# Will this change to a Trainium2 kernel pass its check?

The kernel runs 3 model parts in a row (ast, sdxl, stablelm) on the 8 cores of one Trainium2 chip. It is written with Tile and Bass and kept as a source tree under src/, which a build step joins into one file. The check builds it, runs it in the instruction-level simulator with the race detector on, and compares the outputs with a reference. The source before the change passes.

## The change

~~~diff
--- a/src/ast/attention.py
+++ b/src/ast/attention.py
@@ -3,10 +3,12 @@
 from src.common.mlp import Norm, share
 from src.common.qkv import GROUPS, Split, kqv
 from src.common.residual import project
-def qkv(k, p, i, x, pieces, filler):
+def qkv(k, p, i, x, pieces, filler, after_share=None):
     cols = p.cols
-    norm = Norm(CHUNKS, EPS, lambda c: cols.get(("g_a", i), c), lambda c: cols.get(("b_a", i), c), on_act=2, groups=GROUPS)
-    share(k, p, norm, x, pieces, filler, buffer=p.hTq)
+    g, b = (lambda c, key=key: p.early.get((key, i), c) for key in ("g_a", "b_a"))
+    share(k, p, Norm(CHUNKS, EPS, g, b, on_act=2, groups=GROUPS), x, pieces, filler, buffer=p.hTq)
+    if after_share:
+        after_share()
     k.warm(5, k.arena.banks[5])
     for tally, mark in p.h_ready:
         tally.wait(k.nc.tensor, mark)
@@ -17,7 +19,7 @@
     k.loaded(f"b_o{i}", nc.vector)
     m = k.dve.tick(nc.vector.tensor_tensor(p.xb[:, :WIDTH], p.x[:, :WIDTH], p.wide_of("b_o", i), op=ALU.add))
     tally, mark = p.got["mix"]
-    k.stream.window((60, 61)[i], (tally, mark))
+    k.stream.window((40, 38)[i], (tally, mark))
     tally.wait(nc.tensor, mark)
     return project(k, p, f"ast{i}_o", p.mix_in, CHUNKS, PIECES, k.arena.banks[0:2], m)
 
--- a/src/ast/layer.py
+++ b/src/ast/layer.py
@@ -5,27 +5,35 @@
 from src.common.consts import clear_qk, zero_row
 from src.common.dims import CORES, OWN
 from src.sdxl import memory
-def run(k, p, warm, constants, sdxl):
+def run(k, p, warm, more_loads, stages, sdxl):
     nc = k.nc
-    clear_qk(k, p.Q, p.K, p.V)
     loaded = k.loaded("x", nc.vector)
     pieces = [(0, 384, *loaded), (384, WIDTH, *loaded)]
-    k.warm(14, k.arena.banks[5])
-    p.cols.turn(k.arena.banks[0])
+    k.warm(8, k.arena.banks[5])
+    p.early.turn(k.arena.banks[0])
+    def first_steps():
+        p.cols.turn(k.arena.banks[6])
+        clear_qk(k, p.Q, p.K, p.V)
+        p.x_mark = k.dve.tick(nc.vector.tensor_copy(p.x[:, :WIDTH], p.x_in[:]))
     for i in range(LAYERS):
         x = p.x_in if i == 0 else p.x
         p.ones = zero_row(k, p.Q) if i else 0
-        qkv(k, p, i, x, pieces, warm)
         if i == 0:
-            p.x_mark = k.dve.tick(nc.vector.tensor_copy(p.x[:, :WIDTH], p.x_in[:]))
+            qkv(k, p, i, x, pieces, warm, first_steps)
+        else:
+            qkv(k, p, i, x, pieces, lambda: (memory.turn(k, sdxl), k.warm(5, k.arena.banks[5])))
         v_bias = lambda u, i=i: p.cols.by_layer("b_v", i, u // 2)
-        attend(k, p, HEADS, window=(31, 31)[i], before=constants if i == 1 else None, v_bias=v_bias)
+        attend(k, p, HEADS, window=(31, 31)[i], v_bias=v_bias)
         if i == 0:
-            p.more_loads()
+            more_loads()
         pieces = out(k, p, i)
         if i == 1:
             sdxl.load_wide(k, ("b_o",))
-        pieces = mlp(k, p, i, pieces, i == LAYERS - 1, warm, (lambda: memory.send(k, sdxl)) if i == 1 else None)
+        if i == 0:
+            pieces = mlp(k, p, i, pieces, False, warm)
+        else:
+            between = {4 * (n + 1): stage for n, stage in enumerate(stages)}
+            pieces = mlp(k, p, i, pieces, True, lambda: memory.keys_values(k, sdxl), lambda: memory.send(k, sdxl), between)
     return pieces
 def gather(k, p, y0_all):
     k.dve.wait(k.nc.gpsimd, p.x_mark)
--- a/src/ast/mlp.py
+++ b/src/ast/mlp.py
@@ -1,7 +1,7 @@
 from src.ast.config import CHUNKS, EPS, OWN_BLOCKS, PIECES
 from src.common.dims import ALU, OWN
 from src.common.mlp import Mlp, Norm, biased, hidden, share
-def mlp(k, p, i, pieces, last, filler, after_share=None):
+def mlp(k, p, i, pieces, last, filler, after_share=None, between={}):
     cols = p.cols
     norm = Norm(CHUNKS, EPS, lambda c: cols.get(("g_m", i), c), lambda c: cols.get(("b_m", i), c), on_act=2, groups=(((0,), None), ((1,), "pair")))
     c = Mlp(
@@ -19,7 +19,7 @@
     if after_share:
         after_share()
     xb_mark = biased(k, p, c)
-    hidden(k, p, c)
+    hidden(k, p, c, between)
     sibling(k, p, i)
     return own(k, p, i, xb_mark, p.y0 if last else p.x)
 def product(k, p, i, group, bank, at, cols, stop):
--- a/src/ast/plan.py
+++ b/src/ast/plan.py
@@ -5,15 +5,19 @@
 from src.common.dims import BF16, DIE, F32, HEAD, OWN, P, UNIT
 from src.common.stream import Entry, Side, rows
 from src.common.tally import Slot
-COLUMN_KEYS = ("g_a", "b_a", "g_m", "b_m", "b_up")
+EARLY_KEYS = ("g_a", "b_a")
+COLUMN_KEYS = ("g_m", "b_m", "b_up")
 WIDE_KEYS = ("b_o", "b_down")
 OWN_HEADS = HEADS.units * HEAD
+def early_columns(k):
+    parts = [(key, k.ins[f"ast_{key}"].rearrange("l n -> (l n)")) for key in EARLY_KEYS]
+    return Columns(k, "ast_early", KEPT + KEPT_PLAN["cols"][0], parts, SHARED + SHARED_PLAN["scratch"][0])
 def columns(k):
     parts = [(key, k.ins[f"ast_{key}"].rearrange("l n -> (l n)")) for key in COLUMN_KEYS]
     b_k, b_q, b_v = (k.ins[f"ast_b_{key}"] for key in "kqv")
     parts.append(("b_kq", [(0, 0, b_k[:, 0:P]), (2, 0, b_k[:, P:]), (2, HEAD, b_q[:, :HEAD]), (4, 0, b_q[:, HEAD:])]))
     parts.append(("b_v", [(0, 0, b_v[:, 0:P]), (2, 0, b_v[:, P:]), (2, HEAD, b_v[:, :HEAD])]))
-    return Columns(k, "ast", KEPT + KEPT_PLAN["cols"][0], parts, SHARED + SHARED_PLAN["scratch"][0])
+    return Columns(k, "ast", KEPT + KEPT_PLAN["cols"][0] + 96, parts, SHARED + SHARED_PLAN["scratch"][0] + 256)
 def weights(k):
     out = []
     for i in range(LAYERS):
@@ -47,7 +51,7 @@
         self.part = a.shared("ast_part", [OWN, WIDTH], BF16)
         self.sums_in = a.shared("ast_sums", [OWN, WIDTH], BF16)
         self.got = {}
-        self.cols = columns(k)
+        self.early, self.cols = early_columns(k), columns(k)
     def wide_of(self, key, layer, cols=WIDTH):
         return self.wide[:, WIDE_KEYS.index(key) * 2 + layer, :cols]
     def load_wide(self, k, i, keys=WIDE_KEYS):
--- a/src/common/mlp.py
+++ b/src/common/mlp.py
@@ -33,7 +33,7 @@
 def biased(k, p, c):
     k.loaded(c.wide[0], k.nc.vector)
     return k.dve.tick(k.nc.vector.tensor_tensor(p.xb[:, : c.width], p.x[:, : c.width], c.wide[1], op=ALU.add))
-def hidden(k, p, c):
+def hidden(k, p, c, between={}):
     nc, banks = k.nc, k.arena.banks
     unit = 0
     k.warm(5, banks[5])
@@ -49,6 +49,8 @@
         n = len(slots)
         cols = slice(slots[0] * OWN, (slots[-1] + 1) * OWN)
         for m in range(c.blocks):
+            if unit in between:
+                between[unit]()
             out = p.hid[:, m, cols]
             for i, name in enumerate(names):
                 bank = banks[(len(names) * unit + i) % 6]
--- a/src/schedule.py
+++ b/src/schedule.py
@@ -22,10 +22,11 @@
     a = ast_plan.Plan(k)
     s = sdxl_plan.Plan(k, a)
     q = lm_plan.Plan(k, s)
-    with section(k, "ast"):
+    with section(k, "ast_sdxl", apart=(y0_all,), late=lambda: hand_over(k, y0_all, "y0", ranks=(0,))):
         k.stream.add(stream_order(k, a, s, q))
+        k.stream.window(9)
+        a.early.load(nc.scalar)
         a.cols.load(nc.scalar)
-        k.stream.window(17)
         q.load_table(k)
         k.start_warm()
         identity(k)
@@ -33,23 +34,16 @@
         memory.constants(k, s)
         def warm():
             k.warm(10, k.arena.banks[5])
-        def constants():
-            memory.turn(k, s)
-            s.cols.turn(k.arena.banks[5])
-            lm_plan.constants(k, q, *k.arena.banks[4:6])
-            memory.keys_values(k, s)
         def more_loads():
             s.cols.load(nc.sync)
             q.cols.load(nc.sync)
             q.load_angles(k)
-        a.more_loads = more_loads
-        pieces = ast.run(k, a, warm, constants, s)
-    with section(k, "sdxl_attention", apart=(y0_all,), late=lambda: hand_over(k, y0_all, "y0", ranks=(0,))):
-        pieces = sdxl.attention(k, s, a.y0, pieces, a.x_mark, lambda: ast.gather(k, a, y0_all))
+        stages = [lambda: s.cols.turn(k.arena.banks[6]), *lm_plan.constants(k, q, *k.arena.banks[6:8])]
+        pieces = ast.run(k, a, warm, more_loads, stages, s)
+        sdxl.attention(k, s, a.y0, pieces, a.x_mark, lambda: ast.gather(k, a, y0_all))
     store(tc, outs[0], y0_all)
-    with section(k, "sdxl"):
-        pieces = sdxl.rest(k, s, pieces, lambda: lm.clear(k, q))
-    with section(k, "lm_norm", apart=(y1_all,), late=lambda: hand_over(k, y1_all, "y1", ranks=(0,), eng=nc.sync)):
+    with section(k, "sdxl_lm", apart=(y1_all,), late=lambda: hand_over(k, y1_all, "y1", ranks=(0,), eng=nc.sync)):
+        pieces = sdxl.rest(k, s, a.y0, lambda: lm.clear(k, q))
         lm.norm(k, q, pieces)
         sdxl.gather(k, s, y1_all)
     store(tc, outs[1], y1_all)
--- a/src/sdxl/layer.py
+++ b/src/sdxl/layer.py
@@ -12,11 +12,10 @@
     qkv(k, p, y0, pieces)
     gather()
     attend(k, p, HEADS, window=39, before=lambda: memory.spread_values(k, p), gelu=False)
+def rest(k, p, y0, after_share):
     p.load_wide(k, ("b_co", "b_down"))
     memory.clear_q2(k, p)
-    return out(k, p, y0)
-def rest(k, p, pieces, after_share):
-    return mlp(k, p, cross(k, p, pieces), after_share)
+    return mlp(k, p, cross(k, p, out(k, p, y0)), after_share)
 def gather(k, p, y1_all):
     k.dve.wait(k.nc.gpsimd, p.x_mark)
     k.exchange.send("y1", lambda me, to: [(p.y1[:, :], y1_all[me * OWN : (me + 1) * OWN, :])] if to == 0 else [])
--- a/src/sdxl/plan.py
+++ b/src/sdxl/plan.py
@@ -57,7 +57,7 @@
         return self.wide[:, WIDE_KEYS.index(key), :]
     def columns(self, k):
         parts = [(key, k.ins[f"sdxl_{key}"][:]) for key in COLUMN_KEYS]
-        return Columns(k, "sdxl", KEPT + KEPT_PLAN["cols"][0] + 480, parts, SHARED + SHARED_PLAN["scratch"][0] + 256)
+        return Columns(k, "sdxl", KEPT + KEPT_PLAN["cols"][0] + 480, parts, SHARED + SHARED_PLAN["scratch"][0] + 512)
     def memory_items(self, k):
         return [
             Side("mem", lambda: k.side("mem", self.mem[:], k.ins["sdxl_mem"][:, :]), 4096),
--- a/src/sdxl/self_attention.py
+++ b/src/sdxl/self_attention.py
@@ -29,7 +29,7 @@
     k.dve.tick(nc.vector.tensor_tensor(p.xb[:, :WRAP], y0[:, :], bias[:, :WRAP], op=ALU.add))
     m = k.dve.tick(nc.vector.tensor_tensor(p.xb[:, WRAP:], y0[:, : WIDTH - WRAP], bias[:, WRAP:], op=ALU.add))
     tally, mark = p.got["mix"]
-    k.stream.window(39, (tally, mark))
+    k.stream.window(52, (tally, mark))
     tally.wait(nc.tensor, mark)
     ex.sent("y0").wait(nc.vector, ex.sent("y0").at)
     return project(k, p, "sdxl_o", p.mix_in, CHUNKS, PIECES, k.arena.banks[0:4], m)
--- a/src/stablelm/plan.py
+++ b/src/stablelm/plan.py
@@ -44,12 +44,12 @@
         self.y = a.shared("lm_y", [P, 3, OWN_COLS], BF16)
         self.nmb, self.recs = a.kept("nmb", [P, 4, 4], BF16, tag="lm_nmb"), sdxl.maxima[2]
         self.rows = [k.nc.dram_tensor(f"y2_{t}", [n, WIDTH], BF16) for t, (_, n) in enumerate(BLOCKS)]
-        scratch = SHARED + SHARED_PLAN["scratch"][0] + 768
+        scratch = SHARED + SHARED_PLAN["scratch"][0] + 1024
         self.angles = a.put("lm_angles", [P, 2, 3, ROTARY], BF16, scratch)
         self.anglesT = a.put("lm_anglesT", [32, 2, POSITIONS], BF16, scratch + 192)
     def columns(self, k):
         parts = [(key, k.ins[f"stablelm_{key}"][:]) for key in COLUMN_KEYS]
-        return Columns(k, "lm", KEPT + KEPT_PLAN["cols"][0] + 832, parts, SHARED + SHARED_PLAN["scratch"][0] + 512)
+        return Columns(k, "lm", KEPT + KEPT_PLAN["cols"][0] + 832, parts, SHARED + SHARED_PLAN["scratch"][0] + 768)
     def load_angles(self, k):
         queue = k.nc.sync
         for i, key in enumerate(("cos", "sin")):
@@ -62,38 +62,37 @@
         k.loads["lm_table"].tick(k.nc.gpsimd.dma_start(out=self.tables[:], in_=table[:]), 16)
 def constants(k, p, bank_a, bank_b):
     nc, pool = k.nc, nc_pool(k)
-    p.cols.turn(bank_a)
-    first = p.cols.first["b_a"]
-    p.shift_mark = k.dve.tick(nc.vector.tensor_copy(p.shift[:], p.cols.cols[:, first : first + CHUNKS]))
-    k.loaded("lm_angles", nc.tensor)
-    k.loaded("lm_table", nc.tensor)
-    for i in range(2):
-        bank = bank_b
-        bank.claim(nc.tensor)
-        out = bank.ap.bitcast(BF16)
+    def columns():
+        p.cols.turn(bank_b)
+        first = p.cols.first["b_a"]
+        p.shift_mark = k.dve.tick(nc.vector.tensor_copy(p.shift[:], p.cols.cols[:, first : first + CHUNKS]))
+        k.dve.wait(nc.vector, k.dve.tick(nc.vector.memset(p.anglesT[:], 1.0)))
+        pool(lambda: nc.gpsimd.memset(p.masks[:], 0.0))
+        for i, sign in ((0, 1), (1, -1)):
+            pool(
+                lambda: nc.gpsimd.affine_select(
+                    out=p.masks[:, i], in_=p.masks[:, i], pattern=[[-sign, P]], compare_op=ALU.is_ge, fill=NEVER, base=0, channel_multiplier=sign
+                )
+            )
+    def turn(i):
+        k.loaded("lm_angles", nc.tensor)
+        bank_a.claim(nc.tensor)
+        out = bank_a.ap.bitcast(BF16)
         for c in range(3):
             n = min(P, POSITIONS - c * P)
             ins = nc.tensor.transpose(out[:ROTARY, c * P : c * P + n], p.angles[:n, i, c, :], k.ident[:n, :n])
         k.pe.wait(nc.vector, k.pe.tick(ins))
-        if i == 0:
-            m = k.dve.tick(nc.vector.memset(p.anglesT[:], 1.0))
-            k.dve.wait(nc.vector, m)
-        m = k.dve.tick(nc.vector.tensor_copy(p.anglesT[:ROTARY, i, :], out[:ROTARY, :POSITIONS]))
-        bank.give(k.dve)
-        k.dve.wait(nc.tensor, m)
-        bank = bank_a
-        bank.claim(nc.tensor)
-        ins = nc.tensor.matmul(bank.ap[:, :POSITIONS], lhsT=p.tables[:32, P:], rhs=p.anglesT[:, i, :], start=True, stop=True)
+        p.turned_mark = k.dve.tick(nc.vector.tensor_copy(p.anglesT[:ROTARY, i, :], out[:ROTARY, :POSITIONS]))
+        bank_a.give(k.dve)
+    def spread(i):
+        k.loaded("lm_table", nc.tensor)
+        k.dve.wait(nc.tensor, p.turned_mark)
+        bank_b.claim(nc.tensor)
+        ins = nc.tensor.matmul(bank_b.ap[:, :POSITIONS], lhsT=p.tables[:32, P:], rhs=p.anglesT[:, i, :], start=True, stop=True)
         k.pe.wait(nc.vector, k.pe.tick(ins))
-        k.dve.tick(nc.vector.tensor_copy((p.cos, p.sin)[i][:, :POSITIONS], bank.ap[:, :POSITIONS]))
-        bank.give(k.dve)
-    pool(lambda: nc.gpsimd.memset(p.masks[:], 0.0))
-    for i, sign in ((0, 1), (1, -1)):
-        pool(
-            lambda: nc.gpsimd.affine_select(
-                out=p.masks[:, i], in_=p.masks[:, i], pattern=[[-sign, P]], compare_op=ALU.is_ge, fill=NEVER, base=0, channel_multiplier=sign
-            )
-        )
+        k.dve.tick(nc.vector.tensor_copy((p.cos, p.sin)[i][:, :POSITIONS], bank_b.ap[:, :POSITIONS]))
+        bank_b.give(k.dve)
+    return [columns, lambda: turn(0), lambda: (spread(0), turn(1)), lambda: spread(1)]
 def nc_pool(k):
     def run(emit):
         k.pool.wait(k.nc.gpsimd, k.pool.at)
~~~

## Review

The change moves column tables, splits constants into stages and merges sections. Which files does src/ hold and how are they named, so that the sides of each moved access can be located?

~~~text
$ wc -l src/*
     1 src/NAME
    22 src/ast/attention.py
     8 src/ast/config.py
    33 src/ast/layer.py
    62 src/ast/mlp.py
    61 src/ast/plan.py
   206 src/build.py
   111 src/common/arena.py
   160 src/common/attend.py
    14 src/common/chip.py
    67 src/common/consts.py
    39 src/common/core.py
    16 src/common/dims.py
    81 src/common/exchange.py
    37 src/common/heads.py
    87 src/common/mlp.py
    74 src/common/norm.py
    11 src/common/proj.py
    85 src/common/qkv.py
    20 src/common/residual.py
    26 src/common/section.py
    86 src/common/stream.py
    26 src/common/tally.py
    35 src/main.py
    69 src/schedule.py
    10 src/sdxl/config.py
   141 src/sdxl/cross_attention.py
    23 src/sdxl/layer.py
    85 src/sdxl/memory.py
    90 src/sdxl/mlp.py
    69 src/sdxl/plan.py
    35 src/sdxl/self_attention.py
   102 src/stablelm/attention.py
    16 src/stablelm/config.py
    73 src/stablelm/heads.py
    35 src/stablelm/inputs.py
    32 src/stablelm/layer.py
    31 src/stablelm/output.py
   101 src/stablelm/plan.py
    33 src/stablelm/weights.py
  2313 total
~~~

The listing named the files, with src/common/arena.py at 111 lines. Where does the arena place kept and shared memory, and how large are scratch and cols?

~~~text
$ cat -n src/common/arena.py | sed -n '1,80p'
1	from src.common.dims import BANK, BF16, F32, P
2	from src.common.tally import Slot
3	RING = 91 * 1024
4	KEPT = RING
5	KEPT_PLAN = dict(
6	    ident=(0, 256),
7	    cols=(256, 1024),
8	    wide=(1280, 9216),
9	    x=(10496, 5120),
10	    xb=(15616, 5120),
11	    xn=(20736, 2560),
12	    hT=(23296, 1920),
13	    mix_in=(25216, 1920),
14	    stats=(27136, 192),
15	    small=(27328, 64),
16	    nm2=(27392, 64),
17	    nmb=(27456, 64),
18	    recs=(27520, 64),
19	    onehot=(27584, 1024),
20	    nmc=(28608, 64),
21	    nmcT=(28672, 1152),
22	    kvc=(29824, 832),
23	    lm_tables=(30656, 512),
24	    lm_cos=(31168, 672),
25	    lm_sin=(31840, 672),
26	    lm_masks=(32512, 512),
27	    idle=(33024, 1024),
28	    lm_shift=(34048, 32),
29	    lm_bias=(34080, 32),
30	    token=(34112, 64),
31	)
32	KEPT_BYTES = 34176
33	SHARED = KEPT + KEPT_BYTES
34	SHARED_PLAN = dict(
35	    Q=(0, 3840),
36	    K=(3840, 7680),
37	    V=(11520, 3968),
38	    PT0=(15488, 4608),
39	    PT1=(20096, 4608),
40	    mixT=(24704, 2304),
41	    mixn0=(27008, 384),
42	    mixn1=(27392, 384),
43	    ast_hTq=(49920, 4608),
44	    sdxl_hTq=(57600, 7680),
45	    scratch=(30336, 2304),
46	    KTc=(33280, 2560),
47	    Vs=(27776, 2560),
48	    Vc=(35840, 3840),
49	    mem=(57600, 4096),
50	    memT=(61696, 4096),
51	    q2=(7680, 3840),
52	    PTc=(39680, 3840),
53	    mix_tok=(27904, 2560),
54	    hT_all=(49920, 7680),
55	    sdxl_part=(21760, 7680),
56	    ast_hT=(39680, 2304),
57	    ast_hid=(41984, 4608),
58	    ast_part=(46592, 1536),
59	    ast_sums=(48128, 1536),
60	    sums_in=(39680, 10240),
61	    hid=(57600, 7680),
62	    act0=(65280, 768),
63	    act1=(66048, 768),
64	    lm_hT=(0, 7680),
65	    lm_xres=(12288, 1536),
66	    lm_mix_all=(13824, 10240),
67	    lm_q=(24064, 1344),
68	    lm_k=(25408, 1344),
69	    lm_t0=(26752, 1344),
70	    lm_t1=(28096, 1344),
71	    lm_spun0=(29440, 1344),
72	    lm_spun1=(30784, 1344),
73	    lm_Q=(32128, 2688),
74	    lm_K=(34816, 2688),
75	    lm_PT0=(37504, 1920),
76	    lm_PT1=(39424, 1920),
77	    lm_V=(41344, 1600),
78	    lm_mix=(42944, 1536),
79	    lm_mixT=(44480, 1280),
80	    lm_vT=(45760, 1344),
~~~

Arena line 45 gives scratch 2304 bytes from 30336 and line 7 gives cols 1024 bytes. What does the lm plan place in scratch and cols?

~~~text
$ cat -n src/stablelm/plan.py | sed -n '1,76p'
1	import numpy as np
2	from src.common.arena import KEPT, KEPT_PLAN, SHARED, SHARED_PLAN
3	from src.common.consts import Columns
4	from src.common.dims import ALU, BF16, CORES, F32, HEAD, P
5	from src.common.stream import Entry, rows
6	from src.common.tally import Slot, Tally
7	from src.stablelm.config import BLOCKS, CHUNKS, HEADS, NEVER, OWN, OWN_COLS, PADDED, POSITIONS, ROTARY, WIDTH, XN_CHUNKS, Y_WIDTH
8	COLUMN_KEYS = ("g_a", "b_a", "b_q", "b_k", "b_v")
9	def weights(k):
10	    return [Entry(f"lm_{key}", CHUNKS, rows(k.ins[f"stablelm_w_{key}"], 0, CHUNKS)) for key in ("k", "q", "v", "o")]
11	def tables():
12	    t = np.zeros((P, 2 * P), np.float32)
13	    for m in range(P):
14	        e = m % HEAD
15	        if e < ROTARY:
16	            t[m + ROTARY, m] = -1.0
17	        elif e < 2 * ROTARY:
18	            t[m - ROTARY, m] = 1.0
19	        t[e % ROTARY if e < 2 * ROTARY else ROTARY, P + m] = 1.0
20	    return t
21	class Plan:
22	    def __init__(self, k, sdxl):
23	        a = k.arena
24	        self.got, self.y1 = sdxl.got, sdxl.y1
25	        self.cols = self.columns(k)
26	        self.tables = a.kept("lm_tables", [P, 2 * P], BF16)
27	        self.cos, self.sin = a.kept("lm_cos", [P, PADDED], BF16), a.kept("lm_sin", [P, PADDED], BF16)
28	        self.masks = a.kept("lm_masks", [P, 2, P], BF16)
29	        self.hT = a.kept("hT", [P, XN_CHUNKS, OWN], BF16, tag="lm_hT_own")
30	        self.hT_all = a.shared("lm_hT", [P, CORES, XN_CHUNKS, OWN], BF16)
31	        self.shift, self.bias = a.kept("lm_shift", [P, CHUNKS], BF16), a.kept("lm_bias", [P, 6], F32)
32	        self.mix_all = a.shared("lm_mix_all", [P, CORES, 2, POSITIONS], BF16)
33	        self.xres = a.shared("lm_xres", [P, 3, OWN_COLS], BF16)
34	        self.raw = {n: a.shared(f"lm_{n}", [P, 2, PADDED], BF16) for n in ("q", "k")}
35	        self.turned = [a.shared(f"lm_t{i}", [P, PADDED], F32) for i in range(2)]
36	        self.spun = [a.shared(f"lm_spun{i}", [P, PADDED], F32) for i in range(2)]
37	        self.Q, self.K = (a.shared(n, [P, HEADS, PADDED], BF16) for n in ("lm_Q", "lm_K"))
38	        self.vT = a.shared("lm_vT", [P, 2, PADDED], BF16)
39	        self.V = a.shared("lm_V", [P, 3, HEADS, HEAD + 2], BF16)
40	        self.mix = a.shared("lm_mix", [P, 3, HEADS, HEAD], BF16)
41	        self.PT = [Slot(a.shared(f"lm_PT{i}", [P, 3, POSITIONS], BF16)[:]) for i in range(2)]
42	        self.mixT = a.shared("lm_mixT", [P, 2, POSITIONS], BF16)
43	        self.x_odd = a.shared("lm_x_odd", [OWN, Y_WIDTH], BF16)
44	        self.y = a.shared("lm_y", [P, 3, OWN_COLS], BF16)
45	        self.nmb, self.recs = a.kept("nmb", [P, 4, 4], BF16, tag="lm_nmb"), sdxl.maxima[2]
46	        self.rows = [k.nc.dram_tensor(f"y2_{t}", [n, WIDTH], BF16) for t, (_, n) in enumerate(BLOCKS)]
47	        scratch = SHARED + SHARED_PLAN["scratch"][0] + 768
48	        self.angles = a.put("lm_angles", [P, 2, 3, ROTARY], BF16, scratch)
49	        self.anglesT = a.put("lm_anglesT", [32, 2, POSITIONS], BF16, scratch + 192)
50	    def columns(self, k):
51	        parts = [(key, k.ins[f"stablelm_{key}"][:]) for key in COLUMN_KEYS]
52	        return Columns(k, "lm", KEPT + KEPT_PLAN["cols"][0] + 832, parts, SHARED + SHARED_PLAN["scratch"][0] + 512)
53	    def load_angles(self, k):
54	        queue = k.nc.sync
55	        for i, key in enumerate(("cos", "sin")):
56	            src = k.ins[f"stablelm_{key}"]
57	            k.side("lm_angles", self.angles[:, i, 0:2, :], src[0 : 2 * P, :].rearrange("(c p) f -> p c f", p=P), queue)
58	            k.side("lm_angles", self.angles[: POSITIONS - 2 * P, i, 2, :], src[2 * P :, :], queue)
59	    def load_table(self, k):
60	        table = k.nc.inline_tensor(tables(), name="lm_table")
61	        k.loads["lm_table"] = Tally(k.tc, "load_lm_table")
62	        k.loads["lm_table"].tick(k.nc.gpsimd.dma_start(out=self.tables[:], in_=table[:]), 16)
63	def constants(k, p, bank_a, bank_b):
64	    nc, pool = k.nc, nc_pool(k)
65	    p.cols.turn(bank_a)
66	    first = p.cols.first["b_a"]
67	    p.shift_mark = k.dve.tick(nc.vector.tensor_copy(p.shift[:], p.cols.cols[:, first : first + CHUNKS]))
68	    k.loaded("lm_angles", nc.tensor)
69	    k.loaded("lm_table", nc.tensor)
70	    for i in range(2):
71	        bank = bank_b
72	        bank.claim(nc.tensor)
73	        out = bank.ap.bitcast(BF16)
74	        for c in range(3):
75	            n = min(P, POSITIONS - c * P)
76	            ins = nc.tensor.transpose(out[:ROTARY, c * P : c * P + n], p.angles[:n, i, c, :], k.ident[:n, :n])
~~~

The lm plan line 49 puts anglesT 192 bytes past scratch plus 768. The change passes a dictionary of stages into hidden, which calls each one before its unit. How do hidden, share and biased use banks, tallies and the filler in src/common/mlp.py?

~~~text
$ cat -n src/common/mlp.py | sed -n '1,80p'
1	from src.common.dims import ACTF, ALU, OWN, P
2	from src.common.norm import layer_norm
3	class Norm:
4	    def __init__(self, chunks, eps, gain, shift, on_act, groups, lands_on=(), **layer_norm):
5	        self.chunks, self.eps, self.gain, self.shift, self.on_act = chunks, eps, gain, shift, on_act
6	        self.groups, self.lands_on, self.layer_norm = groups, lands_on, layer_norm
7	class Mlp:
8	    def __init__(self, layer, chunks, blocks, gated, bias, wide, norm, entry, windows):
9	        self.layer, self.chunks, self.blocks, self.gated = layer, chunks, blocks, gated
10	        self.bias, self.wide, self.groups, self.norm, self.entry, self.windows = bias, wide, norm.groups, norm, entry, windows
11	        self.width = chunks * P
12	def share(k, p, c, x, pieces, filler=None, buffer=None, blocks=None):
13	    nc, ex = k.nc, k.exchange
14	    sources = [(x[:, a:z], tally, mark) for a, z, tally, mark in pieces]
15	    buffer = p.hT_all if buffer is None else buffer
16	    out, sent = buffer[:, 0], ex.sent(c.groups[-1][1])
17	    for eng in (nc.vector, nc.scalar):
18	        sent.wait(eng, sent.at)
19	        if p.h_pair_read:
20	            p.h_pair_read[0].wait(eng, p.h_pair_read[1])
21	    p.h_ready = layer_norm(k, x, sources, c.eps, blocks or c.chunks, c.gain, c.shift, k.arena.banks[6:8], c.on_act, out=out, filler=filler, **c.layer_norm)
22	    for tally, mark in p.h_ready:
23	        tally.wait(nc.gpsimd, mark)
24	    if c.lands_on:
25	        ex.drain(*c.lands_on)
26	    src = out.rearrange("p c n -> p (c n)")
27	    names = {s: name for slots, name in c.groups for s in slots if s}
28	    to_slot = lambda me, to: [(src, buffer[:, me ^ to].rearrange("p c n -> p (c n)"))]
29	    ex.send(c.groups[-1][1], to_slot, distances=list(names), ends=lambda d: names[d])
30	    for slots, name in c.groups:
31	        if name:
32	            p.got[name] = ex.got(name, len([s for s in slots if s]))
33	def biased(k, p, c):
34	    k.loaded(c.wide[0], k.nc.vector)
35	    return k.dve.tick(k.nc.vector.tensor_tensor(p.xb[:, : c.width], p.x[:, : c.width], c.wide[1], op=ALU.add))
36	def hidden(k, p, c):
37	    nc, banks = k.nc, k.arena.banks
38	    unit = 0
39	    k.warm(5, banks[5])
40	    names = ("gate", "up") if c.gated else ("up",)
41	    for tally, mark in p.h_ready:
42	        tally.wait(nc.tensor, mark)
43	    for slots, got in c.groups:
44	        if got:
45	            tally, mark = p.got[got]
46	            tally.wait(nc.tensor, mark)
47	        if c.windows.get(got):
48	            k.stream.window(c.windows[got], (tally, mark))
49	        n = len(slots)
50	        cols = slice(slots[0] * OWN, (slots[-1] + 1) * OWN)
51	        for m in range(c.blocks):
52	            out = p.hid[:, m, cols]
53	            for i, name in enumerate(names):
54	                bank = banks[(len(names) * unit + i) % 6]
55	                entry, block, last = c.entry(name, m)
56	                w = k.stream.use(entry)
57	                bank.claim(nc.tensor)
58	                for j in range(c.chunks):
59	                    ins = nc.tensor.matmul(
60	                        bank.ap[:, : n * OWN].rearrange("p (r n) -> p r n", r=n),
61	                        lhsT=w[:, j, block * P : (block + 1) * P],
62	                        rhs=p.hT_all[:, slots[0] : slots[-1] + 1, j, :],
63	                        start=j == 0,
64	                        stop=j == c.chunks - 1,
65	                    )
66	                mark = k.pe.tick(ins)
67	                if last and slots is c.groups[-1][0]:
68	                    k.stream.release(entry, mark)
69	                bias, src = c.bias(name, m), bank.ap[:, : n * OWN]
70	                if i == 0:
71	                    act = p.acts[unit % 2] if c.gated else None
72	                    k.pe.wait(nc.scalar, mark)
73	                    if c.gated:
74	                        act.claim(nc.scalar)
75	                    a = k.act.tick(nc.scalar.activation(act.ap[:, : n * OWN] if c.gated else out, src, ACTF.Gelu_apprx_tanh, bias=bias))
76	                    bank.give(k.act)
77	                else:
78	                    k.pe.wait(nc.vector, mark)
79	                    k.act.wait(nc.vector, a)
80	                    k.dve.tick(nc.vector.scalar_tensor_tensor(out, src, bias, act.ap[:, : n * OWN], ALU.add, ALU.mult))
~~~

Hidden has len(groups) times blocks units with banks 0 to 5. The change calls memory.turn and memory.keys_values at new points and keeps memory.send after the layer 1 mlp share. Which tiles, banks and waits does each of those functions in src/sdxl/memory.py use?

~~~text
$ cat -n src/sdxl/memory.py | sed -n '1,80p'
1	from src.common.dims import BF16, HEAD, P
2	from src.sdxl.config import MEM, MEM_CHUNKS, OWN_KV
3	def constants(k, p):
4	    nc = k.nc
5	    def pool(emit):
6	        k.pool.wait(nc.gpsimd, k.pool.at)
7	        k.pool.tick(emit())
8	    pool(lambda: nc.gpsimd.memset(p.Vc[:, :, HEAD], 1.0))
9	    pool(lambda: nc.gpsimd.memset(p.nmcT[:], 0.0))
10	    pool(lambda: nc.gpsimd.tensor_copy(p.onehot[:], k.ident[:, 0:4].unsqueeze(2).to_broadcast([P, 4, P])))
11	def clear_q2(k, p):
12	    nc = k.nc
13	    k.pe.wait(nc.gpsimd, k.pe.at)
14	    for side, rows in ((0, slice(HEAD, P)), (1, slice(0, HEAD))):
15	        k.pool.wait(nc.gpsimd, k.pool.at)
16	        k.pool.tick(nc.gpsimd.memset(p.q2[rows, :, side, :], 0.0))
17	def turn(k, p):
18	    nc, banks = k.nc, k.arena.banks
19	    k.loaded("mem", nc.tensor)
20	    for h in range(2):
21	        bank = banks[4 + h]
22	        bank.claim(nc.tensor)
23	        out = bank.ap.bitcast(BF16)
24	        for j in range(8):
25	            c = 8 * h + j
26	            ins = nc.tensor.transpose(out[:, j * P : (j + 1) * P], p.mem[:, c * P : (c + 1) * P], k.ident[:])
27	        k.pe.wait(nc.scalar, k.pe.tick(ins))
28	        dst = p.memT[:, 8 * h : 8 * h + 8, :]
29	        k.act.tick(nc.scalar.copy(dst, out.rearrange("p (c m) -> p c m", c=8)))
30	        bank.give(k.act)
31	    p.memT_mark = k.act.at
32	def keys_values(k, p):
33	    keys(k, p)
34	    values(k, p)
35	def keys(k, p):
36	    nc, bank = k.nc, k.arena.banks[4]
37	    w = k.stream.use("sdxl_ck")
38	    k.act.wait(nc.tensor, p.memT_mark)
39	    bank.claim(nc.tensor)
40	    for rows, col in ((P, 0), (OWN_KV - P, P)):
41	        for c in range(MEM_CHUNKS):
42	            ins = nc.tensor.matmul(
43	                bank.ap[:rows, col : col + MEM], lhsT=w[:, c, col : col + rows], rhs=p.memT[:, c, :], start=c == 0, stop=c == MEM_CHUNKS - 1
44	            )
45	    m = k.pe.tick(ins)
46	    k.stream.release("sdxl_ck", m)
47	    k.pe.wait(nc.scalar, m)
48	    k.act.tick(nc.scalar.copy(p.k_own[:, 0, :], bank.ap[:, :MEM]))
49	    k.act.tick(nc.scalar.copy(p.k_own[: OWN_KV - P, 1, :], bank.ap[: OWN_KV - P, MEM : 2 * MEM]))
50	    bank.give(k.act)
51	def values(k, p):
52	    nc, bank = k.nc, k.arena.banks[5]
53	    w = k.stream.use("sdxl_cv")
54	    bank.claim(nc.tensor)
55	    for c in range(MEM_CHUNKS):
56	        ins = nc.tensor.matmul(bank.ap[:, :OWN_KV], lhsT=p.memT[:, c, :], rhs=w[:, c, :], start=c == 0, stop=c == MEM_CHUNKS - 1)
57	    m = k.pe.tick(ins)
58	    k.stream.release("sdxl_cv", m)
59	    k.pe.wait(nc.scalar, m)
60	    k.act.tick(nc.scalar.copy(p.v_own[:], bank.ap[:, :OWN_KV]))
61	    bank.give(k.act)
62	    p.v_own_mark = k.act.at
63	def send(k, p):
64	    k.act.wait(k.nc.gpsimd, p.v_own_mark)
65	    k.exchange.send("memory", lambda me, to: key_moves(p, me) + value_moves(p, me))
66	    p.got["memory"] = k.exchange.got("memory", 8)
67	def cuts(start, count, *steps):
68	    edges = {0, count}
69	    for origin, step in steps:
70	        edges |= {e for e in range(1, count) if (start + e - origin) % step == 0}
71	    edges = sorted(edges)
72	    return [(a, b - a) for a, b in zip(edges, edges[1:])]
73	def key_moves(p, me):
74	    out, first = [], OWN_KV * me
75	    for s, n in cuts(first, OWN_KV, (0, P), (first, P)):
76	        g = first + s
77	        out.append((p.k_own[s % P : s % P + n, s // P, :], p.KTc[g % P : g % P + n, g // P, :]))
78	    return out
79	def value_moves(p, me):
80	    return [(p.v_own[:], p.Vs[:, OWN_KV * me : OWN_KV * (me + 1)])]
~~~

Arena lines 44, 49 and 50 put sdxl_hTq over mem and memT, and keys_values now reads memT after the layer 1 mix exchange. What does a remote send wait for at its destination?

~~~text
$ cat -n src/common/exchange.py | sed -n '1,80p'
1	from concourse import bass
2	from src.common.chip import ARMS, ENGINES, FAR, NEAR, place_of, rank_of
3	from src.common.dims import CORES, DIE
4	from src.common.tally import Tally
5	PORTS = 32
6	class Exchange:
7	    def __init__(self, k):
8	        self.k, self.nc = k, k.nc
9	        self.arrivals, self.departures = {}, {}
10	        self.engines = {}
11	    def arrived(self, name):
12	        if name not in self.arrivals:
13	            self.arrivals[name] = Tally(self.k.tc, f"arrived_{name}")
14	        return self.arrivals[name]
15	    def sent(self, name):
16	        if name not in self.departures:
17	            self.departures[name] = Tally(self.k.tc, f"sent_{name}")
18	        return self.departures[name]
19	    def send(self, name, plan, distances=range(CORES), ends=None):
20	        ends = ends or (lambda d: name)
21	        near_only = all(d < DIE for d in distances)
22	        for d in distances:
23	            self.arrived(ends(d))
24	            self.engines[ends(d)] = 2 * ENGINES if near_only else ENGINES
25	        counts, idle = set(), []
26	        for arm in self.nc.gpsimd.switch_core_id(n=ARMS):
27	            me = rank_of(arm)
28	            transfers = []
29	            for mask, group in ((NEAR | FAR, range(0, 4)),) if near_only else ((NEAR, range(0, 4)), (FAR, range(4, 8))):
30	                pieces = []
31	                for d in distances:
32	                    if d not in group:
33	                        continue
34	                    moves = plan(me, me ^ d)
35	                    end = dict(write_sem=self.arrived(ends(d)).sem, **place_of(arm, me ^ d))
36	                    moves = [m for src, dst in moves for m in cut(src, dst)]
37	                    if mask == FAR:
38	                        moves = moves[len(moves) // 2 :] + moves[: len(moves) // 2]
39	                    pieces += [([src], [bass.Dst(dst, **end)]) for src, dst in moves]
40	                if pieces:
41	                    transfers.append(bass.RemoteDMATransfer(dma_engine_mask=mask, pieces=pieces))
42	            if transfers:
43	                self.nc.gpsimd.remote_dma_fused(transfers, local_sem=self.sent(name).sem)
44	                counts.add(ENGINES * (2 if near_only else len(transfers)))
45	            else:
46	                idle.append(rank_of(arm))
47	        assert len(counts) == 1, (name, counts)
48	        if idle:
49	            for arm in self.nc.gpsimd.switch_core_id(n=ARMS):
50	                if rank_of(arm) in idle:
51	                    self.nc.gpsimd.sem_inc(self.sent(name).sem, max(counts))
52	        self.sent(name).expect(counts.pop())
53	    def spread(self, name, src, slot, eng):
54	        self.send(name, lambda me, to: [(src, slot(me))], distances=(2, 4, 6, 1), ends=lambda d: f"{name}{d}")
55	        copy, tally = (eng.tensor_copy, self.k.dve) if eng is self.nc.vector else (eng.copy, self.k.act)
56	        for arm in eng.switch_core_id(n=ARMS):
57	            copy(slot(rank_of(arm)), src).then_inc(tally.sem, 1)
58	        marks = [(tally, tally.expect(1)), self.got(f"{name}1", 1)]
59	        for d in (2, 4, 6):
60	            tally, mark = self.got(f"{name}{d}", 1)
61	            marks.append((tally, mark))
62	            tally.wait(self.nc.gpsimd, mark)
63	            self.send(f"{name}_on", lambda me, to, d=d: [(slot(me ^ d), slot(me ^ d))], distances=(1,))
64	        return marks + [self.got(f"{name}_on", 3)]
65	    def reached(self, eng, marks, halfway):
66	        tally, mark = marks[2]
67	        tally.wait(eng, mark)
68	        halfway()
69	        for tally, mark in marks:
70	            tally.wait(eng, mark)
71	    def got(self, name, senders):
72	        return self.arrived(name), self.arrived(name).expect(self.engines[name] * senders)
73	    def drain(self, *names):
74	        for name, tally in self.departures.items():
75	            if not names or name in names:
76	                tally.wait(self.nc.gpsimd, tally.at)
77	def cut(src, dst):
78	    side = dst if "SB" in str(dst.space) else src
79	    first, n = side.start_partition(), side.shape[0]
80	    edges = [0] + [e for e in range(1, n) if (first + e) % PORTS == 0] + [n]
~~~

The sender side of sdxl hTq is in the self attention file named by the change. Which groups does sdxl share send to, and what waits stand before that send?

~~~text
$ cat -n src/sdxl/self_attention.py | sed -n '1,35p'
1	from src.common.dims import ALU
2	from src.common.mlp import Norm, share
3	from src.common.qkv import GROUPS, Split, kqv
4	from src.common.residual import project
5	from src.sdxl.config import CHUNKS, EPS, HEADS, PIECES, WIDTH
6	WRAP = 768
7	def qkv(k, p, y0, pieces):
8	    cols = p.cols
9	    norm = Norm(
10	        CHUNKS,
11	        EPS,
12	        lambda c: cols.get("g_a", c),
13	        lambda c: cols.get("b_a", c),
14	        on_act=3,
15	        groups=GROUPS,
16	        targets=lambda b: [b, b + 6] if b < 4 else [b],
17	    )
18	    pieces = pieces + [(0, WIDTH - WRAP, *pieces[-1][2:])]
19	    share(k, p, norm, y0, pieces, lambda: k.warm(10, k.arena.banks[5]), buffer=p.hTq, blocks=WRAP // 128)
20	    k.warm(5, k.arena.banks[5])
21	    for tally, mark in p.h_ready:
22	        tally.wait(k.nc.tensor, mark)
23	    kqv(k, p, Split("sdxl", HEADS, CHUNKS))
24	def out(k, p, y0):
25	    nc, ex = k.nc, k.exchange
26	    bias = p.wide_of("b_o")
27	    k.loaded("sdxl_b_o", nc.vector)
28	    k.dve.wait(nc.vector, p.x_mark)
29	    k.dve.tick(nc.vector.tensor_tensor(p.xb[:, :WRAP], y0[:, :], bias[:, :WRAP], op=ALU.add))
30	    m = k.dve.tick(nc.vector.tensor_tensor(p.xb[:, WRAP:], y0[:, : WIDTH - WRAP], bias[:, WRAP:], op=ALU.add))
31	    tally, mark = p.got["mix"]
32	    k.stream.window(39, (tally, mark))
33	    tally.wait(nc.tensor, mark)
34	    ex.sent("y0").wait(nc.vector, ex.sent("y0").at)
35	    return project(k, p, "sdxl_o", p.mix_in, CHUNKS, PIECES, k.arena.banks[0:4], m)
~~~

The rest of the layer 1 mlp stands between keys_values and the sdxl share in the changed order. Which cores exchange sums in src/ast/mlp.py, and what does the last layer wait for before pieces are returned?

~~~text
$ cat -n src/ast/mlp.py | sed -n '1,62p'
1	from src.ast.config import CHUNKS, EPS, OWN_BLOCKS, PIECES
2	from src.common.dims import ALU, OWN
3	from src.common.mlp import Mlp, Norm, biased, hidden, share
4	def mlp(k, p, i, pieces, last, filler, after_share=None):
5	    cols = p.cols
6	    norm = Norm(CHUNKS, EPS, lambda c: cols.get(("g_m", i), c), lambda c: cols.get(("b_m", i), c), on_act=2, groups=(((0,), None), ((1,), "pair")))
7	    c = Mlp(
8	        f"ast{i}",
9	        CHUNKS,
10	        OWN_BLOCKS,
11	        gated=False,
12	        bias=lambda name, m: cols.get(("b_up", i), m),
13	        wide=(f"b_down{i}", p.wide_of("b_down", i)),
14	        norm=norm,
15	        entry=lambda name, m: (f"ast{i}_up{m // CHUNKS}", m % CHUNKS, m % CHUNKS == CHUNKS - 1),
16	        windows={},
17	    )
18	    share(k, p, norm, p.x, pieces, filler)
19	    if after_share:
20	        after_share()
21	    xb_mark = biased(k, p, c)
22	    hidden(k, p, c)
23	    sibling(k, p, i)
24	    return own(k, p, i, xb_mark, p.y0 if last else p.x)
25	def product(k, p, i, group, bank, at, cols, stop):
26	    for m in range(OWN_BLOCKS):
27	        w = k.stream.use(f"ast{i}_down{m // CHUNKS}")
28	        lhsT = p.hid[:, m, group * OWN : (group + 1) * OWN]
29	        ins = k.nc.tensor.matmul(bank.ap[:OWN, :cols], lhsT=lhsT, rhs=w[:, m % CHUNKS, at : at + cols], start=m == 0, stop=stop and m == OWN_BLOCKS - 1)
30	    return ins
31	def sibling(k, p, i):
32	    nc, ex = k.nc, k.exchange
33	    ex.sent("sum").wait(nc.vector, ex.sent("sum").at)
34	    for (_, _, at, cols), bank in zip(PIECES, k.arena.banks[0:2]):
35	        bank.claim(nc.tensor)
36	        k.pe.wait(nc.vector, k.pe.tick(product(k, p, i, 1, bank, at, cols, True)))
37	        k.dve.tick(nc.vector.tensor_copy(p.part[:, at : at + cols], bank.ap[:OWN, :cols]))
38	        bank.give(k.dve)
39	    k.dve.wait(nc.gpsimd, k.dve.at)
40	    ex.send("sum", lambda me, to: [(p.part[:], p.sums_in[:])], distances=(1,))
41	    p.got["sum"] = ex.got("sum", 1)
42	def own(k, p, i, xb_mark, x):
43	    nc, out = k.nc, []
44	    banks = k.arena.banks[2:4]
45	    for (_, _, at, cols), bank in zip(PIECES, banks):
46	        bank.claim(nc.tensor)
47	        ins = product(k, p, i, 0, bank, at, cols, False)
48	    m = k.pe.tick(ins)
49	    for j in range(2):
50	        k.stream.release(f"ast{i}_down{j}", m)
51	    tally, mark = p.got["sum"]
52	    tally.wait(nc.tensor, mark)
53	    for (_, _, at, cols), bank in zip(PIECES, banks):
54	        part = slice(at, at + cols)
55	        ins = nc.tensor.matmul(bank.ap[:OWN, :cols], lhsT=k.ident[:OWN, :OWN], rhs=p.sums_in[:, part], start=False, stop=True)
56	        k.pe.wait(nc.vector, k.pe.tick(ins))
57	        k.dve.wait(nc.vector, xb_mark)
58	        m = k.dve.tick(nc.vector.tensor_tensor(x[:, part], bank.ap[:OWN, :cols], p.xb[:, part], op=ALU.add))
59	        bank.give(k.dve)
60	        out.append((at, at + cols, k.dve, m))
61	    p.x_mark = k.dve.at
62	    return out
~~~

The remote group list GROUPS and kqv come from src/common/qkv.py in the import of the change. Which groups does GROUPS have, and which marks does kqv wait for and release?

~~~text
$ cat -n src/common/qkv.py | sed -n '1,80p'
1	from src.common.dims import ACTF, ALU, DIE, HEAD, OWN, P, UNIT
2	from src.common.heads import QUARTER, by_chunk, far_plan
3	GROUPS = (((0,), None), ((1,), "pair_a"), ((2, 3), "die_a"))
4	class Split:
5	    def __init__(self, layer, heads, chunks, bias=None):
6	        self.layer, self.heads, self.chunks, self.bias, units = layer, heads, chunks, bias, heads.units
7	        self.contents = [("k", u) for u in range(units)] + [("q", u) for u in range(units)]
8	        self.k_blocks = (units + 1) // 2
9	def kqv(k, p, s):
10	    units, ex, banks, pool = s.heads.units, k.exchange, k.arena.banks, k.nc.gpsimd
11	    kq_banks, v_banks = banks[:units], banks[units : min(8, units + DIE)]
12	    for slots, got in GROUPS:
13	        if got:
14	            tally, mark = p.got[got]
15	            tally.wait(k.nc.tensor, mark)
16	        last = slots is GROUPS[-1][0]
17	        marks = [block(k, p, s, b, slots, kq_banks[b]) for b in range(s.k_blocks)]
18	        if last:
19	            for b, mark in enumerate(marks):
20	                evacuate(k, p, s, b, kq_banks[b], mark)
21	            if "past" in p.got:
22	                tally, mark = p.got["past"]
23	                tally.wait(pool, mark)
24	            send(k, p, "k", far_plan(units, K=p.K))
25	        for slot in slots:
26	            values(k, p, s, slot, v_banks[slot % len(v_banks)])
27	        if last:
28	            k.stream.release(f"{s.layer}_v")
29	            send(k, p, "v", far_plan(units, V=p.V))
30	        for b in range(s.k_blocks, units):
31	            mark = block(k, p, s, b, slots, kq_banks[b])
32	            if last:
33	                evacuate(k, p, s, b, kq_banks[b], mark)
34	    k.stream.release(f"{s.layer}_kq")
35	    p.h_pair_read = (k.pe, k.pe.at)
36	def send(k, p, name, plan):
37	    for tally in (k.dve, k.act):
38	        tally.wait(k.nc.gpsimd, tally.at)
39	    k.exchange.send(name, plan, distances=(DIE,))
40	    p.got[name] = k.exchange.got(name, 1)
41	def block(k, p, s, b, slots, bank):
42	    w = k.stream.use(f"{s.layer}_kq")
43	    a, z = slots[0], slots[-1] + 1
44	    if a == 0:
45	        bank.claim(k.nc.tensor)
46	    out = by_chunk(bank.ap[:, :UNIT], a, z - a)
47	    for c in range(s.chunks):
48	        h = p.hTq[:, a:z, c, :].rearrange("p s (c t) -> p s c t", t=QUARTER)
49	        ins = k.nc.tensor.matmul(out, lhsT=w[:, c, b * P : (b + 1) * P], rhs=h, start=c == 0, stop=c == s.chunks - 1)
50	    return k.pe.tick(ins)
51	def evacuate(k, p, s, b, bank, mark):
52	    nc = k.nc
53	    for side, (eng, tally) in enumerate(((nc.vector, k.dve), (nc.scalar, k.act))):
54	        name, u = s.contents[2 * b + side]
55	        rows = slice(side * HEAD, (side + 1) * HEAD)
56	        sent = k.exchange.sent("k")
57	        if name == "k":
58	            sent.wait(eng, sent.at)
59	        k.pe.wait(eng, mark)
60	        dst = p.K[0:HEAD, 0, u, :] if name == "k" else p.Q[0:HEAD, u * UNIT : (u + 1) * UNIT]
61	        src, bias = bank.ap[rows, :UNIT], s.bias(b)[rows] if s.bias else None
62	        if eng is nc.vector:
63	            tally.tick(nc.vector.tensor_copy(dst, src) if bias is None else nc.vector.tensor_scalar(dst, src, bias, None, ALU.add))
64	        else:
65	            tally.tick(nc.scalar.copy(dst, src) if bias is None else nc.scalar.activation(dst, src, ACTF.Identity, bias=bias))
66	        bank.give(tally)
67	def values(k, p, s, slot, bank):
68	    nc, units = k.nc, s.heads.units
69	    w = k.stream.use(f"{s.layer}_v")
70	    bank.claim(nc.tensor)
71	    cols = units * HEAD
72	    for c in range(s.chunks):
73	        ins = nc.tensor.matmul(bank.ap[:OWN, :cols], lhsT=p.hTq[:, slot, c, :], rhs=w[:, c, :], start=c == 0, stop=c == s.chunks - 1)
74	    mark = k.pe.tick(ins)
75	    to, engines = slice(QUARTER * slot, QUARTER * (slot + 1)), ((nc.vector, k.dve), (nc.scalar, k.act))
76	    for chunk in range(3):
77	        eng, tally = engines[(slot + chunk) % 2]
78	        sent = k.exchange.sent("v")
79	        sent.wait(eng, sent.at)
80	        k.pe.wait(eng, mark)
~~~

The attend routine takes before and gelu arguments and it had carried the constants in layer 1 before the change. Where does before run, which banks and tallies does attend use, and when is mix sent?

~~~text
$ cat -n src/common/attend.py | sed -n '1,80p'
1	from src.common.dims import ACTF, ALU, AXIS, BF16, DIE, HEAD, P, SCALE, UNIT
2	from src.common.heads import by_chunk, mix_plan
3	def attend(k, p, heads, window, before=None, gelu=True, v_bias=None):
4	    ex, nc = k.exchange, k.nc
5	    att = Attention(k, heads, p)
6	    k.stream.window(window, p.got["v"])
7	    def after_unit(u):
8	        ex.drain("k", "v")
9	        k.act.wait(nc.gpsimd, k.act.at)
10	        ex.send("mix", mix_plan(heads, u, p.mixT, p.mix_in), distances=range(DIE))
11	        if u == heads.units - 1:
12	            n = ex.sent("past").at // 8
13	            ex.send("past", lambda me, to: [(k.ident[:32, 0:1], k.token[:, n : n + 1])], distances=(DIE,))
14	            p.got["past"] = ex.got("past", 1)
15	    ready = [(k.pool, p.ones), (k.act, k.act.at), (k.dve, k.dve.at)]
16	    ex.sent("mix").wait(nc.scalar, ex.sent("mix").at)
17	    if before:
18	        before()
19	    k.warm(2, k.arena.banks[7])
20	    att.run(ready, p.got["k"], p.got["v"], after_unit, v_bias)
21	    p.got["mix"] = ex.got("mix", DIE * heads.units)
22	    if gelu:
23	        nc.scalar.preload_act_table(ACTF.Gelu_apprx_tanh)
24	    k.warm(8, k.arena.banks[5])
25	class Attention:
26	    def __init__(self, k, heads, p):
27	        self.k, self.h = k, heads
28	        self.Q, self.K, self.V, self.mixT, self.PT, self.mixn = p.Q, p.K, p.V, p.mixT, p.PT, p.mixn
29	        b = k.arena.banks
30	        self.s_banks, self.t_banks, self.a_bank, self.r_bank = b[0:2], [b[2:4], b[4:6]], b[6], b[7]
31	        self.nm2, self.nmb, self.recs = p.maxima
32	        self.row_marks, self.t_marks, self.norm_marks, self.scored = {}, {}, {}, 0
33	    def run(self, ready, far_k, far_v, after_unit, v_bias):
34	        nc = self.k.nc
35	        self.far_k, self.far_v, self.after_unit, self.v_bias = far_k, far_v, after_unit, v_bias
36	        for tally, mark in ready:
37	            tally.wait(nc.tensor, mark)
38	        last = self.h.units - 1
39	        steps = [(0, tb, half) for half in range(2) for tb in range(3)]
40	        steps += [(u, tb, half) for u in range(1, last + 1) for tb in range(3) for half in range(2)]
41	        def scores(n, warm=0):
42	            for s in steps[:n]:
43	                self.score(*s)
44	                self.k.warm(warm, self.a_bank, P)
45	            del steps[:n]
46	        scores(6, warm=1)
47	        self.row(0)
48	        scores(2)
49	        lag = None
50	        for u in range(last + 1):
51	            for j in range(3):
52	                self.probs(u, j)
53	                scores(1 if (u, j) > (0, 0) else 2)
54	                if lag is not None:
55	                    self.values(*lag)
56	                lag = (u, j)
57	                if j == 1 and u < last:
58	                    self.row(u + 1)
59	                if j == 2 and u > 0:
60	                    self.turn(u - 1)
61	                scores(1)
62	        self.values(*lag)
63	        self.turn(last)
64	    def score(self, u, tb, half):
65	        k, nc = self.k, self.k.nc
66	        q0, bank = u * UNIT, self.s_banks[self.scored % 2]
67	        self.scored += 1
68	        if half == 1:
69	            self.far_k[0].wait(nc.tensor, self.far_k[1])
70	        bank.claim(nc.tensor)
71	        q = self.Q[:, q0 + tb * P : q0 + (tb + 1) * P]
72	        m = k.pe.tick(nc.tensor.matmul(bank.ap[:, :UNIT], lhsT=q, rhs=self.K[:, half, u, :], start=True, stop=True))
73	        k.pe.wait(nc.vector, m)
74	        k.dve.tick(nc.vector.tensor_reduce(self.nm2[:, u % 2, tb, half : half + 1], bank.ap[:, :UNIT], axis=AXIS.X, op=ALU.max, negate=True))
75	        bank.give(k.dve)
76	        if (tb, half) == (2, 1):
77	            k.dve.wait(nc.vector, k.dve.at)
78	            if u >= 2:
79	                k.pe.wait(nc.vector, self.row_marks[u - 2][0])
80	            nm = self.nm2[:, u % 2]
~~~

The lines show memory.keys reading memT after the layer 1 mix wait, while sdxl share sends die_a to distances 2 and 3 into hTq bytes over memT. Which uses of memory arrivals, h_pair_read, memT and drain stand in src/, and does anything order them?

~~~text
$ grep -rnE '"memory"|memT|drain\(|die_a|h_pair_read|\.hTq|spread_values|got\["' src
src/sdxl/self_attention.py:19:    share(k, p, norm, y0, pieces, lambda: k.warm(10, k.arena.banks[5]), buffer=p.hTq, blocks=WRAP // 128)
src/sdxl/self_attention.py:31:    tally, mark = p.got["mix"]
src/sdxl/layer.py:14:    attend(k, p, HEADS, window=39, before=lambda: memory.spread_values(k, p), gelu=False)
src/sdxl/mlp.py:15:        lands_on=("k", "v", "mix", "memory", "past"),
src/sdxl/mlp.py:28:    tally, mark = p.got["past"]
src/sdxl/plan.py:33:        self.hTq, self.h_pair_read = a.shared("sdxl_hTq", [P, DIE, CHUNKS, OWN], BF16), None
src/sdxl/plan.py:38:        self.memT = a.shared("memT", [P, MEM_CHUNKS, MEM], BF16)
src/sdxl/memory.py:28:        dst = p.memT[:, 8 * h : 8 * h + 8, :]
src/sdxl/memory.py:31:    p.memT_mark = k.act.at
src/sdxl/memory.py:38:    k.act.wait(nc.tensor, p.memT_mark)
src/sdxl/memory.py:43:                bank.ap[:rows, col : col + MEM], lhsT=w[:, c, col : col + rows], rhs=p.memT[:, c, :], start=c == 0, stop=c == MEM_CHUNKS - 1
src/sdxl/memory.py:56:        ins = nc.tensor.matmul(bank.ap[:, :OWN_KV], lhsT=p.memT[:, c, :], rhs=w[:, c, :], start=c == 0, stop=c == MEM_CHUNKS - 1)
src/sdxl/memory.py:65:    k.exchange.send("memory", lambda me, to: key_moves(p, me) + value_moves(p, me))
src/sdxl/memory.py:66:    p.got["memory"] = k.exchange.got("memory", 8)
src/sdxl/memory.py:81:def spread_values(k, p):
src/sdxl/memory.py:82:    tally, mark = p.got["memory"]
src/schedule.py:60:        k.exchange.drain()
src/common/arena.py:50:    memT=(61696, 4096),
src/common/mlp.py:19:        if p.h_pair_read:
src/common/mlp.py:20:            p.h_pair_read[0].wait(eng, p.h_pair_read[1])
src/common/mlp.py:25:        ex.drain(*c.lands_on)
src/common/mlp.py:84:    p.h_pair_read = (k.pe, k.pe.at)
src/common/exchange.py:73:    def drain(self, *names):
src/common/attend.py:6:    k.stream.window(window, p.got["v"])
src/common/attend.py:8:        ex.drain("k", "v")
src/common/attend.py:14:            p.got["past"] = ex.got("past", 1)
src/common/attend.py:20:    att.run(ready, p.got["k"], p.got["v"], after_unit, v_bias)
src/common/attend.py:21:    p.got["mix"] = ex.got("mix", DIE * heads.units)
src/common/qkv.py:3:GROUPS = (((0,), None), ((1,), "pair_a"), ((2, 3), "die_a"))
src/common/qkv.py:22:                tally, mark = p.got["past"]
src/common/qkv.py:35:    p.h_pair_read = (k.pe, k.pe.at)
src/common/qkv.py:48:        h = p.hTq[:, a:z, c, :].rearrange("p s (c t) -> p s c t", t=QUARTER)
src/common/qkv.py:73:        ins = nc.tensor.matmul(bank.ap[:OWN, :cols], lhsT=p.hTq[:, slot, c, :], rhs=w[:, c, :], start=c == 0, stop=c == s.chunks - 1)
src/ast/mlp.py:41:    p.got["sum"] = ex.got("sum", 1)
src/ast/mlp.py:51:    tally, mark = p.got["sum"]
src/ast/plan.py:34:        self.hTq = a.shared("ast_hTq", [P, DIE, CHUNKS, OWN], BF16)
src/ast/plan.py:44:        self.h_pair_read = None
src/ast/attention.py:9:    share(k, p, norm, x, pieces, filler, buffer=p.hTq)
src/ast/attention.py:19:    tally, mark = p.got["mix"]
src/stablelm/output.py:7:    p.got["lm_mix", b] = k.exchange.spread(f"lm_mix{b}_", p.mixT[:, b, :], lambda r: p.mix_all[:, r, b, :], nc.scalar)
(48 lines in all)
~~~

The lines shown take the memory arrival at memory.py line 82, called in sdxl attend after share, while sdxl/mlp.py line 15 names memory in lands_on, for a drain of sends; so no wait in those lines orders die_a after a peer's keys_values. The slot size of sdxl_hTq decides whether slots 2 and 3 reach memT, and it follows from chunks and OWN. What are the values of OWN, DIE, P, CHUNKS, MEM, OWN_KV, POSITIONS, ROTARY and block counts in src/?

~~~text
$ grep -rnE '^(OWN|DIE|P|UNIT|HEAD|CORES|TOKENS|CHUNKS|MEM|MEM_CHUNKS|OWN_KV|POSITIONS|ROTARY|OWN_BLOCKS|WIDTH|LAYERS|HEADS|PIECES|PADDED)[ ,=].*=?' src
src/main.py:3:DIE = ("core_b", "hbm")
src/sdxl/config.py:2:WIDTH = 1280
src/sdxl/config.py:3:CHUNKS = 10
src/sdxl/config.py:4:OWN_BLOCKS = 10
src/sdxl/config.py:5:MEM = 128
src/sdxl/config.py:6:MEM_CHUNKS = 16
src/sdxl/config.py:7:OWN_KV = 160
src/sdxl/config.py:9:HEADS = Heads(5)
src/sdxl/config.py:10:PIECES = tuple((str(i // 2), 320 * (i % 2), 320 * i, 320) for i in range(4))
src/common/dims.py:2:P = 128
src/common/dims.py:3:CORES = 8
src/common/dims.py:4:DIE = 4
src/common/dims.py:5:TOKENS = 768
src/common/dims.py:6:OWN = TOKENS // CORES
src/common/dims.py:8:HEAD = 64
src/common/dims.py:9:UNIT = 384
src/ast/config.py:2:LAYERS = 2
src/ast/config.py:3:WIDTH = 768
src/ast/config.py:4:CHUNKS = 6
src/ast/config.py:5:OWN_BLOCKS = 12
src/ast/config.py:6:PIECES = (("", 0, 0, 384), ("", 384, 384, 384))
src/ast/config.py:8:HEADS = Heads(3)
src/stablelm/config.py:1:WIDTH = 2048
src/stablelm/config.py:2:CHUNKS = 16
src/stablelm/config.py:4:POSITIONS = 320
src/stablelm/config.py:5:OWN = 48
src/stablelm/config.py:7:PADDED = OWN * SENDERS
src/stablelm/config.py:9:HEADS = 4
src/stablelm/config.py:10:ROTARY = 8
~~~

The constants give sdxl slots of 1920 bytes, so slots 2 and 3 span 61440 to 65280, over memT at 61696. What remains is whether the unordered write to memT decides the outcome of the check.

## Verdict

1. The change moves keys_values from layer 1 attend to the layer 1 mlp share, after out. memory.py lines 43 and 56 read memT on Tensor there.
2. Before, it ran at attend line 18, ahead of the mix sends to the whole die; out waits for mix, so each core's reads came before a peer's sdxl share.
3. arena.py lines 44 and 50: sdxl_hTq starts at 57600, memT spans 61696 to 65792. A slot is 10*96*2 = 1920 bytes, so slots 2 and 3 span 61440 to 65280, over memT. qkv.py line 3 names them die_a, from distances 2 and 3.
4. After out, the mlp exchanges pair and sum at distance 1. The memory message is waited for in spread_values, after share, and Exchange.send waits for no receiver. A core can send die_a while the peer at distance 2 or 3 reads memT: nothing read orders them.
5. Closed: anglesT ends at 30336+1024+192+1280 = 32832, before KTc at 33280; stages run at units 4 to 20 of 24; banks 4 and 5 are claimed in memory.py.
6. Open: the second merged section, whose cross attention was not read, and later windows.
7. The memT write weighs most: likely a data race.

Forecast: data race.

## The check

~~~text
tile_stack_ast_sdxl_stablelm.py: 38 modules, 2154 lines
E   concourse.bass_interp.WorkerRaceCondition: Worker process crashed during simulation: 1 (exit code 1), 2 (exit code 1), 3 (exit code 1), 4 (exit code 1), 5 (exit code 1), 6 (exit code 1), 7 (exit code 1), 8 (exit code 1)
E   Worker 1 raised bass_rust.RaceCondition: Single-core race (core 0)
E   WRITE(timed_kernel/V_110) without proper synchronization with prior op WRITE(timed_kernel/V_110) which is DVE instruction #16, but this WRITE is only synchronized with DVE instructions through #13.
E   Prior Instruction I-637 : DVE Memset out=[dt.bfloat16@timed_kernel/V_110_set:[[1980, 128], [1, 990]]] mode=Const constant=16256  update:S[dve_done]++1 layer=timed_kernel
E   Current Instruction I-669 : DVE TensorCopy wait:S[pe_done]>=7 out=[dt.bfloat16@timed_kernel/V_110_set:[[1980, 32], [198, 3], [1, 64]]] in=[dt.float32@psum_set+1536:[[4096, 32], [1, 192]]]  update:S[dve_done]++1 layer=timed_kernel
E   Prior WRITE AP: PhysicalAccessPattern(ap=[[1980, 128], [1, 990]], offset=0, dtype=dt.bfloat16, dynamic_ap_info=None, memref='timed_kernel/V_110', memsetref='timed_kernel/V_110_set', shape_register=None, bass_ap=None)
E   Current WRITE AP: PhysicalAccessPattern(ap=[[1980, 32], [198, 3], [1, 64]], offset=0, dtype=dt.bfloat16, dynamic_ap_info=None, memref='timed_kernel/V_110', memsetref='timed_kernel/V_110_set', shape_register=None, bass_ap=None)
E   Shadow view of prior WRITE:118
E   Shadow view of current WRITE:121
E   Prior Instruction Traceback:
E     File "test_sim_stack_ast_sdxl_stablelm.py", line 1161, in test_tile_stack_ast_sdxl_stablelm
E       _rtest()
E     File "test_sim_stack_ast_sdxl_stablelm.py", line 867, in test_tile_stack_ast_sdxl_stablelm
E       _ret = tile_stack_ast_sdxl_stablelm_kernel(tc, ins, outs)
E     File "src/main.py:35, in tile_stack_ast_sdxl_stablelm_kernel
E       schedule__run(tc, ins, outs)
E     File "src/schedule.py:42, in schedule__run
E       pieces = ast_layer__run(k, a, warm, more_loads, stages, s)
E     File "src/ast/layer.py:22, in ast_layer__run
E       ast_attention__qkv(k, p, i, x, pieces, warm, first_steps)
E     File "src/ast/attention.py:11, in ast_attention__qkv
E       after_share()
E     File "src/ast/layer.py:16, in first_steps
E       common_consts__clear_qk(k, p.Q, p.K, p.V)
E     File "src/common/consts.py:60, in common_consts__clear_qk
E       k.dve.tick(nc.vector.memset(V[:, 0], 1.0))
E   Current Instruction Traceback:
E     File "test_sim_stack_ast_sdxl_stablelm.py", line 1161, in test_tile_stack_ast_sdxl_stablelm
E       _rtest()
E     File "test_sim_stack_ast_sdxl_stablelm.py", line 867, in test_tile_stack_ast_sdxl_stablelm
E       _ret = tile_stack_ast_sdxl_stablelm_kernel(tc, ins, outs)
E     File "src/main.py:35, in tile_stack_ast_sdxl_stablelm_kernel
E       schedule__run(tc, ins, outs)
E     File "src/schedule.py:42, in schedule__run
E       pieces = ast_layer__run(k, a, warm, more_loads, stages, s)
E     File "src/ast/layer.py:22, in ast_layer__run
E       ast_attention__qkv(k, p, i, x, pieces, warm, first_steps)
E     File "src/ast/attention.py:15, in ast_attention__qkv
E       common_qkv__kqv(k, p, common_qkv__Split(f"ast{i}", ast_config__HEADS, ast_config__CHUNKS, bias=lambda b: cols.by_layer("b_kq", i, b)))
E     File "src/common/qkv.py:26, in common_qkv__kqv
...
E     File "src/common/qkv.py:83, in common_qkv__values
E       tally.tick(nc.vector.tensor_copy(dst, src) if eng is nc.vector else nc.scalar.copy(dst, src))
E   caused by RuntimeError: in instruction I-669: OpDebugInfo(OpDebugInfoData { op_name: None, tensorizer_id: None, filename: Some("tile_stack_ast_sdxl_stablelm.py"), lineno: Some(790), bass_funcname: Some("common_qkv__values"), kernel_name: Some("test_tile_stack_ast_sdxl_stablelm:timed_kernel"), 
E   (The other workers' errors are in this exception's `raised`, and on stderr.)
1 failed
~~~

## Finding the cause

The check answered the open question differently: the race is on V, where the Vector memset of consts.py line 60 is instruction 16 and the copy of qkv.py line 83 is covered through 13. Which waits does values make on Vector before that copy?

~~~text
$ cat -n src/common/qkv.py | sed -n '66,85p'
66	        bank.give(tally)
67	def values(k, p, s, slot, bank):
68	    nc, units = k.nc, s.heads.units
69	    w = k.stream.use(f"{s.layer}_v")
70	    bank.claim(nc.tensor)
71	    cols = units * HEAD
72	    for c in range(s.chunks):
73	        ins = nc.tensor.matmul(bank.ap[:OWN, :cols], lhsT=p.hTq[:, slot, c, :], rhs=w[:, c, :], start=c == 0, stop=c == s.chunks - 1)
74	    mark = k.pe.tick(ins)
75	    to, engines = slice(QUARTER * slot, QUARTER * (slot + 1)), ((nc.vector, k.dve), (nc.scalar, k.act))
76	    for chunk in range(3):
77	        eng, tally = engines[(slot + chunk) % 2]
78	        sent = k.exchange.sent("v")
79	        sent.wait(eng, sent.at)
80	        k.pe.wait(eng, mark)
81	        rows = slice(QUARTER * chunk, QUARTER * (chunk + 1))
82	        dst, src = p.V[to, 0, 0:units, chunk, 0:HEAD], bank.ap[rows, :cols].rearrange("p (u e) -> p u e", u=units)
83	        tally.tick(nc.vector.tensor_copy(dst, src) if eng is nc.vector else nc.scalar.copy(dst, src))
84	    for _, tally in engines:
85	        bank.give(tally)
~~~

The lines to be changed stand in the changed src/ast/layer.py, and the traceback names lines 16 and 22 there. How does first_steps read now?

~~~text
$ cat -n src/ast/layer.py | sed -n '1,42p'
1	from src.ast.attention import out, qkv
2	from src.ast.config import HEADS, LAYERS, WIDTH
3	from src.ast.mlp import mlp
4	from src.common.attend import attend
5	from src.common.consts import clear_qk, zero_row
6	from src.common.dims import CORES, OWN
7	from src.sdxl import memory
8	def run(k, p, warm, more_loads, stages, sdxl):
9	    nc = k.nc
10	    loaded = k.loaded("x", nc.vector)
11	    pieces = [(0, 384, *loaded), (384, WIDTH, *loaded)]
12	    k.warm(8, k.arena.banks[5])
13	    p.early.turn(k.arena.banks[0])
14	    def first_steps():
15	        p.cols.turn(k.arena.banks[6])
16	        clear_qk(k, p.Q, p.K, p.V)
17	        p.x_mark = k.dve.tick(nc.vector.tensor_copy(p.x[:, :WIDTH], p.x_in[:]))
18	    for i in range(LAYERS):
19	        x = p.x_in if i == 0 else p.x
20	        p.ones = zero_row(k, p.Q) if i else 0
21	        if i == 0:
22	            qkv(k, p, i, x, pieces, warm, first_steps)
23	        else:
24	            qkv(k, p, i, x, pieces, lambda: (memory.turn(k, sdxl), k.warm(5, k.arena.banks[5])))
25	        v_bias = lambda u, i=i: p.cols.by_layer("b_v", i, u // 2)
26	        attend(k, p, HEADS, window=(31, 31)[i], v_bias=v_bias)
27	        if i == 0:
28	            more_loads()
29	        pieces = out(k, p, i)
30	        if i == 1:
31	            sdxl.load_wide(k, ("b_o",))
32	        if i == 0:
33	            pieces = mlp(k, p, i, pieces, False, warm)
34	        else:
35	            between = {4 * (n + 1): stage for n, stage in enumerate(stages)}
36	            pieces = mlp(k, p, i, pieces, True, lambda: memory.keys_values(k, sdxl), lambda: memory.send(k, sdxl), between)
37	    return pieces
38	def gather(k, p, y0_all):
39	    k.dve.wait(k.nc.gpsimd, p.x_mark)
40	    k.exchange.send("y0", lambda me, to: [(p.y0[:, :], y0_all[me * OWN : (me + 1) * OWN, :])] if to == 0 else [])
41	    k.exchange.got("y0", CORES)
~~~

The lines show that values waits on Vector for the sent tally and for Tensor, and for no Vector tick. What remains is whether putting the clears ahead of the turn ends this race.

The detector names two Vector writes of V on one core: the memset of consts.py line 60, instruction 16, and the copy of qkv.py line 83, whose waits reach Vector through 13. values waits for sent and Tensor (lines 79 and 80), not for Vector. Before the change, clear_qk ran first and cols.turn followed; its wait on its own Vector copy (consts.py lines 45 to 48) comes after the memset and so covered it. The change calls cols.turn first and clear_qk second in first_steps (src/ast/layer.py lines 15 and 16), so that wait stops at the copy before the memsets. Calling clear_qk first restores the cover and keeps both off the start of the kernel.

~~~diff
--- a/src/ast/layer.py
+++ b/src/ast/layer.py
@@ -12,8 +12,8 @@
     k.warm(8, k.arena.banks[5])
     p.early.turn(k.arena.banks[0])
     def first_steps():
+        clear_qk(k, p.Q, p.K, p.V)
         p.cols.turn(k.arena.banks[6])
-        clear_qk(k, p.Q, p.K, p.V)
         p.x_mark = k.dve.tick(nc.vector.tensor_copy(p.x[:, :WIDTH], p.x_in[:]))
     for i in range(LAYERS):
         x = p.x_in if i == 0 else p.x
~~~

The race on V should end, because the Vector wait in cols.turn now follows the memsets. The check may still fail: the die_a write into sdxl_hTq over a peer's memT has no order in the lines read, so a data race there is likely to be reported next.

~~~text
tile_stack_ast_sdxl_stablelm.py: 38 modules, 2154 lines
E   concourse.bass_interp.WorkerRaceCondition: Worker process crashed during simulation: 1 (exit code 1), 2 (exit code 1), 3 (exit code 1), 4 (exit code 1), 5 (exit code 1), 6 (exit code 1), 7 (exit code 1), 8 (exit code 1)
E   Worker 1 raised bass_rust.RaceCondition: Multi-core race on timed_kernel/sdxl_hTq_134: prior op issued by core 0, current op issued by core 2 (detected on core 0)
E   WRITE(timed_kernel/sdxl_hTq_134) without proper synchronization with prior op READ(timed_kernel/memT_137) which is core 0 PE instruction #739, but this WRITE is only synchronized with core 0 PE instructions through #686.
E   Prior Instruction I-5900 :  PE Matmult wait:S[load7]>=48 out=[dt.float32@psum_set+2560:[[4096, 128], [1, 160]]] in=[dt.bfloat16@timed_kernel/ring_94_set+32512:[[46592, 128], [1, 160]], dt.bfloat16@timed_kernel/memT_137_set:[[2048, 128], [1, 128]]] start_tensor_calc=True stop_tensor_calc=False tile_size=(128, 128) tile_position=(0, 0)  layer=timed_kernel
E   Current Instruction I-7120 :  PL RemoteDMAHostgenTriggerAnt out=[dt.bfloat16@timed_kernel/sdxl_hTq_134_set+960:[[3840, 32], [1, 960]], dt.bfloat16@timed_kernel/sdxl_hTq_134_set+123840:[[3840, 32], [1, 960]], dt.bfloat16@timed_kernel/sdxl_hTq_134_set+246720:[[3840, 32], [1, 960]], dt.bfloat16@timed_kernel/sdxl_hTq_134_set+369600:[[3840, 32], [1, 960]], dt.bfloat16@timed_kernel/sdxl_hTq_134_set+1920:[[3840, 32], [1, 960]], dt.bfloat16@timed_kernel/sdxl_hTq_134_set+124800:[[3840, 32], [1, 960]], dt.bfloat16@timed_kernel/sdxl_hTq_134_set+247680:[[3840, 32], [1, 960]], dt.bfloat16@timed_kernel/sdxl_hTq_134_set+370560:[[3840, 32], [1, 960]], dt.bfloat16@timed_kernel/sdxl_hTq_134_set+2880:[[3840, 32], [1, 960]], dt.bfloat16@timed_kernel/sdxl_hTq_134_set+125760:[[3840, 32], [1, 960]], dt.bfloat16@timed_kernel/sdxl_hTq_134_set+248640:[[3840, 32], [1, 960]], dt.bfloat16@timed_kernel/sdxl_hTq_134_set+371520:[[3840, 32], [1, 960]]] in=[dt.bfloat16@timed_kernel/sdxl_hTq_134_set:[[3840, 32], [1, 960]], dt.bfloat16@timed_kernel/sdxl_hTq_134_set+122880:[[3840, 32], [1, 960]], dt.bfloat16@timed_k
E   Prior READ AP: PhysicalAccessPattern(ap=[[2048, 128], [1, 128]], offset=0, dtype=dt.bfloat16, dynamic_ap_info=None, memref='timed_kernel/memT_137', memsetref='timed_kernel/memT_137_set', shape_register=None, bass_ap=None)
E   Current WRITE AP: PhysicalAccessPattern(ap=[[3840, 32], [1, 960]], offset=370560, dtype=dt.bfloat16, dynamic_ap_info=None, memref='timed_kernel/sdxl_hTq_134', memsetref='timed_kernel/sdxl_hTq_134_set', shape_register=None, bass_ap=None)
E   Shadow view of prior READ:796
E   Shadow view of current WRITE:1170
E   Prior Instruction Traceback:
E     File "test_sim_stack_ast_sdxl_stablelm.py", line 1161, in test_tile_stack_ast_sdxl_stablelm
E       _rtest()
E     File "test_sim_stack_ast_sdxl_stablelm.py", line 867, in test_tile_stack_ast_sdxl_stablelm
E       _ret = tile_stack_ast_sdxl_stablelm_kernel(tc, ins, outs)
E     File "src/main.py:35, in tile_stack_ast_sdxl_stablelm_kernel
E       schedule__run(tc, ins, outs)
E     File "src/schedule.py:42, in schedule__run
E       pieces = ast_layer__run(k, a, warm, more_loads, stages, s)
E     File "src/ast/layer.py:36, in ast_layer__run
E       pieces = ast_mlp__mlp(k, p, i, pieces, True, lambda: sdxl_memory__keys_values(k, sdxl), lambda: sdxl_memory__send(k, sdxl), between)
E     File "src/ast/mlp.py:18, in ast_mlp__mlp
E       common_mlp__share(k, p, norm, p.x, pieces, filler)
E     File "src/common/mlp.py:21, in common_mlp__share
E       p.h_ready = common_norm__layer_norm(k, x, sources, c.eps, blocks or c.chunks, c.gain, c.shift, k.arena.banks[6:8], c.on_act, out=out, filler=filler, **c.layer_norm)
E     File "src/common/norm.py:44, in common_norm__layer_norm
E       filler()
E     File "src/ast/layer.py:36, in <lambda>
E       pieces = ast_mlp__mlp(k, p, i, pieces, True, lambda: sdxl_memory__keys_values(k, sdxl), lambda: sdxl_memory__send(k, sdxl), between)
E     File "src/sdxl/memory.py:34, in sdxl_memory__keys_values
E       sdxl_memory__values(k, p)
E     File "src/sdxl/memory.py:56, in sdxl_memory__values
E       ins = nc.tensor.matmul(bank.ap[:, :sdxl_config__OWN_KV], lhsT=p.memT[:, c, :], rhs=w[:, c, :], start=c == 0, stop=c == sdxl_config__MEM_CHUNKS - 1)
E   Current Instruction Traceback:
E     File "test_sim_stack_ast_sdxl_stablelm.py", line 1161, in test_tile_stack_ast_sdxl_stablelm
E       _rtest()
E     File "test_sim_stack_ast_sdxl_stablelm.py", line 867, in test_tile_stack_ast_sdxl_stablelm
E       _ret = tile_stack_ast_sdxl_stablelm_kernel(tc, ins, outs)
E     File "src/main.py:35, in tile_stack_ast_sdxl_stablelm_kernel
E       schedule__run(tc, ins, outs)
E     File "src/schedule.py:43, in schedule__run
...
E       self.nc.gpsimd.remote_dma_fused(transfers, local_sem=self.sent(name).sem)
E     File "concourse/bass.py", line 778, in checked
E   (The other workers' errors are in this exception's `raised`, and on stderr.)
1 failed
~~~

The race on V is gone, and the check now names the write of core 2 into sdxl_hTq over memT, read by core 0 at memory.py line 56. Which placements are there in src/ outside the two plans, and is 57344 to 57600 free?

~~~text
$ grep -rnE '\.put\(|SHARED_PLAN|alloc_sbuf' src
src/sdxl/plan.py:1:from src.common.arena import KEPT, KEPT_PLAN, SHARED, SHARED_PLAN
src/sdxl/plan.py:40:        self.v_own = a.put("v_own", [MEM, OWN_KV], BF16, KEPT + KEPT_PLAN["kvc"][0] + 512)
src/sdxl/plan.py:60:        return Columns(k, "sdxl", KEPT + KEPT_PLAN["cols"][0] + 480, parts, SHARED + SHARED_PLAN["scratch"][0] + 512)
src/common/arena.py:34:SHARED_PLAN = dict(
src/common/arena.py:89:        base = nc.alloc_sbuf_tensor("arena", [P, TOTAL // 4], F32)
src/common/arena.py:93:        self.ring = self.put("ring", [P, RING // 2], BF16, 0)
src/common/arena.py:97:        t = self.nc.alloc_sbuf_tensor_at(name, list(shape), dtype, offset=self.start + offset)
src/common/arena.py:104:        off, size = SHARED_PLAN[name]
src/common/arena.py:111:        return self.put(name, shape, dtype, offset)
src/common/consts.py:23:        self.rows = k.arena.put(f"{name}_rows", [P, P], BF16, rows_at)
src/common/consts.py:24:        self.cols = k.arena.put(f"{name}_cols", [P, total], F32, offset)
src/ast/plan.py:3:from src.common.arena import KEPT, KEPT_PLAN, SHARED, SHARED_PLAN
src/ast/plan.py:14:    return Columns(k, "ast_early", KEPT + KEPT_PLAN["cols"][0], parts, SHARED + SHARED_PLAN["scratch"][0])
src/ast/plan.py:20:    return Columns(k, "ast", KEPT + KEPT_PLAN["cols"][0] + 96, parts, SHARED + SHARED_PLAN["scratch"][0] + 256)
src/ast/plan.py:33:        self.x_in = a.put("x_in", [OWN, WIDTH], BF16, SHARED + SHARED_PLAN["PT1"][0])
src/ast/plan.py:36:        self.y0 = a.put("ast_y0", [OWN, WIDTH], BF16, KEPT + KEPT_PLAN["x"][0] + 3072)
src/stablelm/plan.py:2:from src.common.arena import KEPT, KEPT_PLAN, SHARED, SHARED_PLAN
src/stablelm/plan.py:47:        scratch = SHARED + SHARED_PLAN["scratch"][0] + 1024
src/stablelm/plan.py:48:        self.angles = a.put("lm_angles", [P, 2, 3, ROTARY], BF16, scratch)
src/stablelm/plan.py:49:        self.anglesT = a.put("lm_anglesT", [32, 2, POSITIONS], BF16, scratch + 192)
src/stablelm/plan.py:52:        return Columns(k, "lm", KEPT + KEPT_PLAN["cols"][0] + 832, parts, SHARED + SHARED_PLAN["scratch"][0] + 768)
~~~

The placements shown leave 57344 to 57600 to hT_all alone, which sdxl mlp fills later. With memT there, its end at 61440 meets the start of slot 2, and the transposes of mem come before mix. What remains is whether this layout is ordered throughout.

Core 2's die_a write into sdxl_hTq on core 0 meets core 0's values matmul reading memT (memory.py line 56). The change calls keys_values as the filler of the layer 1 mlp share (src/ast/layer.py line 36), after the mix exchange that had ordered it; pair and sum reach distance 1, and the memory message is awaited after the sdxl share. Slots 2 and 3 span 61440 to 65280, memT 61696 to 65792. With memT at 57344 to 61440 it shares slots 0 and 1: slot 0 is local and follows Tensor, slot 1 comes from distance 1, whose sum follows the reads. mem at 61440 to 65536 is read before mix. hT_all reaches 57344 to 57600 after the next mix.

~~~diff
--- a/src/common/arena.py
+++ b/src/common/arena.py
@@ -46,8 +46,8 @@
     KTc=(33280, 2560),
     Vs=(27776, 2560),
     Vc=(35840, 3840),
-    mem=(57600, 4096),
-    memT=(61696, 4096),
+    mem=(61440, 4096),
+    memT=(57344, 4096),
     q2=(7680, 3840),
     PTc=(39680, 3840),
     mix_tok=(27904, 2560),
~~~

The race between the die_a write and the read of memT should end, because slots 2 and 3 no longer share bytes with memT. The check likely passes; the cross attention inside the second merged section stayed unread, and a wait could be missing there.

~~~text
tile_stack_ast_sdxl_stablelm.py: 38 modules, 2154 lines
Relative error of output 0 in the simulator: 3.940e-03
Relative error of output 1 in the simulator: 4.774e-03
Relative error of output 2 in the simulator: 4.948e-03
1 passed
~~~

The fix was run again with one part left out at a time (lines of the changed kernel):
- src/ast/layer.py:15: needed; without it: E   concourse.bass_interp.WorkerFailure: Worker process crashed during simulation: 1 (exit code 1), 2 (exit code 1), 3 (exit code 1), 4 (exit code 1), 5 (exit code 1), 6 (exit code 1), 7 (exit code 1)
- src/ast/layer.py:16: needed; without it: E   concourse.bass_interp.WorkerRaceCondition: Worker process crashed during simulation: 1 (exit code 1), 2 (exit code 1), 3 (exit code 1), 4 (exit code 1), 5 (exit code 1), 6 (exit code 1), 7 (exit c
- src/common/arena.py:49: needed; without it: E   concourse.bass_interp.WorkerRaceCondition: Worker process crashed during simulation: 1 (exit code 1), 2 (exit code 1), 3 (exit code 1), 4 (exit code 1), 5 (exit code 1), 6 (exit code 1), 7 (exit c

## Why

The change lost two orders. In first_steps of src/ast/layer.py, p.cols.turn came before clear_qk, so the Vector wait in turn no longer covered the memset of V (consts.py line 60), and the copy at qkv.py line 83 raced with it; with the calls swapped, the next run reported another pair. keys_values had moved behind the layer 1 mix wait, so core 2's die_a write into sdxl_hTq raced with core 0's read of memT (memory.py line 56); with mem and memT moved in arena.py, the check passed. In these runs an access moved past the wait or exchange that had covered it raced; before the change and in the version that passed, a Vector wait covered the V memset, and die_a either followed the memT reads through mix or shared no bytes with memT.

Read before the verdict: src/common/arena.py:1-80, src/stablelm/plan.py:1-76, src/common/mlp.py:1-80, src/sdxl/memory.py:1-80, src/common/exchange.py:1-80, src/sdxl/self_attention.py:1-35, src/ast/mlp.py:1-62, src/common/qkv.py:1-80, src/common/attend.py:1-80.
